# Will this change to a Trainium2 kernel pass its check?

The kernel runs 3 model parts in a row (falcon, hunyuan, whisper) on the 8 cores of one Trainium2 chip. It is written with Tile and Bass and kept as a source tree under src/, which a build step joins into one file. The check builds it, runs it in the instruction-level simulator with the race detector on, and compares the outputs with a reference. The source before the change passes.

## The change

~~~diff
--- a/src/common/layout.py
+++ b/src/common/layout.py
@@ -36,7 +36,7 @@
     wmod345=R0, p=R4, cpt=R4 + 4096, mix2=R4 + 7168, mix2T=R4 + 9984, q2=R4 + 12096, x2b=R4 + 13632, csq=R4 + 15744,
     qc=R5, cT=R5 + 3072, x2rows=R5 + 5184, rall=R5 + 8000, x2tok=R5 + 11072, cAll=R3,
     w_up=R1, part=R1 + 16896, w_down=R0, gate=R0 + 16896, hid=R0 + 22528,
-    t4=R4, o=R4 + 5632, xb=R4 + 7168, u3=R4 + 17856, recv=R2, outg=R2 + 16896,
+    t4=R4, o=R4 + 5632, xb=R4 + 7168, u3=R4 + 17856, recv0=R1 + 25344, outg0=R1 + 28160, recv=R2, outg=R2 + 16896,
 )
 EARLY = [(E1, R2 - 1568), (E2, E3)]
 HUNYUAN_KEPT = [(E3, SHARED[0])]
@@ -47,7 +47,7 @@
     xot=(1, 2), mxt=(3,), acc=(0, 1, 2),
     cacc=(0, 1), cs=(3, 4, 7, 3, 0, 1, 4, 7), css=(2,), ctp=(5,), cpv=(6,), m2t=(2,), coacc=(0, 1, 7),
     mean=(3,), var=(4,), gps=(6, 7, 6), bps=(5,), xps=(6, 7),
-    up=(0, 1, 2, 3, 4, 5), dn=(0, 1, 2, 3, 4, 0, 1, 2, 3, 4, 0, 1, 2, 3, 4, 0, 1, 0),
+    up=(0, 1, 2, 3, 4, 5), dn=(6, 7, 6, 0, 1, 2) + (0, 1) * 6,
 )
 WHISPER = dict(
     mem0=R2, mem1=R2 + 2560, mem2=R2 + 5120,
@@ -55,7 +55,7 @@
 )
 WHISPER_EARLY = [(E1, R2), (E2, E3), (R4 + 9280, R4 + 17856)]
 WHISPER_BESIDE = [(R3, E2), (R1 + 7680, R1 + 16896), (R5, R5 + 11072), (R4 + 17856, R0), (R0 + 31744, R5),
-                  (R1 + 25344, R3), (R0 + 16896, R0 + 22528)]
+                  (R0 + 16896, R0 + 22528), (R2 + 16896, R2 + 19712)]
 WHISPER_BEHIND = [(R1 + 16896, R1 + 25344), (R0 + 26368, R0 + 31744), (R0 + 12800, R0 + 16896), (R4, R4 + 9280),
                   (R2 + 12800, R2 + 16896), (R2 + 19712, R1)]
 WHISPER_KEPT = WHISPER_BESIDE + WHISPER_BEHIND
@@ -90,10 +90,11 @@
     ffn = _of(HUNYUAN, w_up=16896, part=8448, w_down=16896, gate=5632, hid=9216, t4=6336, xb=2112, u3=4608,
               recv=33792, cAll=16896, rall=3072, x2tok=2112)
     _apart("whisper's first weights beside hunyuan's ffn", ffn + HUNYUAN_KEPT + WHISPER_EARLY)
-    down = _of(HUNYUAN, part=8448, w_down=16896, hid=9216, t4=5632, o=2112, recv=33792, x2tok=2112)
+    down = _of(HUNYUAN, part=8448, w_down=16896, hid=9216, t4=5632, o=2112, recv0=5632, recv=16896, x2tok=2112)
+    down.append((R2 + 19712, R2 + 33792))
     down += _of(WHISPER, memT=7680)
     _apart("whisper's first stages beside hunyuan's down projection", down + HUNYUAN_KEPT + WHISPER_EARLY + WHISPER_BESIDE)
     late = _of(WHISPER, memT=7680, w_up=12800, w_down=12800, w_coO=2560, w_coC=1280)
-    outg = (HUNYUAN["outg"], HUNYUAN["outg"] + 2816)
+    outg = (HUNYUAN["outg0"], HUNYUAN["outg0"] + 2816)
     _apart("whisper's x beside its own tiles", late + WHISPER_KEPT + WHISPER_EARLY + [outg])
 
--- a/src/hunyuan/ffn.py
+++ b/src/hunyuan/ffn.py
@@ -63,7 +63,7 @@
             copy(nc, ACT, part[:, cols], d)
             if cols.stop == D:
                 how = dict(rearrange="R p (S n) -> S p R n", sizes={"n": SL})
-                k.exchange.broadcast(k.recv[tt][:], part[:], "down", **how)
+                k.exchange.broadcast(k.recv[tt][:], part[:], "down" if tt else "sent", **how)
         return out
     def tile(self, tt):
         with self.k.nc.named_scope(f"down_tile{tt}"):
@@ -79,7 +79,7 @@
             nc.vector.tensor_tensor(t4[:, 1, :], t4[:, 0, :], k.gsl[:], ALU.mult)
             nc.vector.tensor_tensor(o[:], t4[:, 1, :], k.x2tok[:, tt, :], ALU.add)
             if tt == 0:
-                k.outg[tt].share(k.exchange, o[:], "down")
+                k.outg[tt].share(k.exchange, o[:], "sent")
                 k.outg[tt].store(nc.sync, k.out[block(tt), :])
             else:
                 k.outg[tt].to_rank0(k.exchange, o[:], own=True, group="down")
--- a/src/hunyuan/plan.py
+++ b/src/hunyuan/plan.py
@@ -65,7 +65,9 @@
     k.rall = k.at("rall", [128, 8, OWN], F32)
     k.x2tok = k.at("x2tok", [128, NT, SL], BF)
     k.cAll = [k.at("cAll", [128, 8, KT, HALF], BF, plus=8448 * hf) for hf in range(2)]
-    k.exchange.open(Block([k.m345, *k.cAll, k.rall, k.x2tok], 7))
+    k.recv = [k.at("recv0", [128, 8, SL], BF)]
+    k.outg = [Rows(k.at("outg0", [128, 8, SL], BF))]
+    k.exchange.open(Block([k.m345, *k.cAll, k.rall, k.x2tok, k.recv[0], k.outg[0]], 9))
     k.x2T = k.xpT
     alloc_cross(k)
     q2 = [cq_group(k, 0)]
@@ -106,7 +108,7 @@
     turn_mix2(k, 8, KT)
     warm_pe(k, 1, 4)
     co_part(k, accs, 8, KT)
-def ffn_up(k, meanwhile, load_next):
+def ffn_up(k, down, meanwhile, load_next):
     nc = k.nc
     centre(k)
     meanwhile[0]()
@@ -129,10 +131,16 @@
     own_gate(k)
     load_next()
     up_first(k, {4: lambda: residual_rows(k)})
-    for ht in range(HT):
-        up_second(k, ht)
+    up_second(k, 0)
+    up_second(k, 1)
+    down.tile(0)
+    up_second(k, 2)
+    up_second(k, 3)
+    up_second(k, 4)
+    down.finish(0)
+    up_second(k, 5)
 def down_tiles(k):
-    k.recv = [k.at("recv", [128, 8, SL], BF, plus=2816 * i) for i in range(NT)]
-    k.outg = [Rows(k.at("outg", [128, 8, SL], BF, plus=2816 * i)) for i in range(NT)]
-    return [*k.recv, *k.outg]
+    k.recv += [k.at("recv", [128, 8, SL], BF, plus=2816 * i) for i in range(1, NT)]
+    k.outg += [Rows(k.at("outg", [128, 8, SL], BF, plus=2816 * i)) for i in range(1, NT)]
+    return [*k.recv[1:], *k.outg[1:]]
 
--- a/src/schedule.py
+++ b/src/schedule.py
@@ -24,12 +24,12 @@
     hunyuan.to_x1(h)
     hunyuan.to_x2(h, lambda: load_ahead(w))
     pieces = [lambda: turn_ahead(w, 0), lambda: [turn_ahead(w, f) for f in (1, 2)]]
-    hunyuan.ffn_up(h, pieces, load_next=lambda: load_whisper(w))
+    down = Down(h)
+    hunyuan.ffn_up(h, down, pieces, load_next=lambda: load_whisper(w))
     tiles = [*hunyuan.down_tiles(h), *whisper.receive_tiles(w)]
-    program.exchange.open(Block(tiles, 13 + 20))
+    program.exchange.open(Block(tiles, 11 + 20))
     whisper.take_rows(w, h.outg[0])
     whisper.start(w)
-    down = Down(h)
     whisper.to_x1(w, down)
     whisper.to_cross_mix(w, down)
     whisper.to_output(w)
--- a/src/whisper/plan.py
+++ b/src/whisper/plan.py
@@ -48,75 +48,71 @@
     k.bg = background(k)
     k.bg.units.update(down.units)
     run, warm = k.bg.run, lambda n, bank=4: keep_warm(k, n, bank)
-    down.tile(0)
     down.tile(1)
     k.lnA, out = feature_columns(k, k.rowsA, "lnA", "lnA", F32)
     out()
     qkv_bias(k)
-    down.finish(0)
     load_rest(k)
-    down.tile(2)
-    down.finish(1)
     more_constants(k)
-    down.tile(3)
     ln1_normalize(k)
-    run("D40 D41")
+    run("D20 D21")
     ln1_transpose(k)
-    run("D42")
+    run("D22")
     out = residual_columns(k)
     project_qkv(k, 0)
     project_qkv(k, 1)
     out()
-    down.finish(2)
+    down.finish(1)
     evacuate_qk(k)
     swap_c(k)
     project_qkv(k, 2)
     self_transposes(k)
-    run("k_bias K00")
+    run("D30")
     self_scores(k, 0)
     self_scores(k, 1)
     evacuate_v(k)
-    run("K01 D50")
+    run("D31 D32")
     self_softmax(k, 0)
     self_softmax(k, 1)
     self_mix_transpose(k, (0, 1))
     self_mix(k, (0, 1))
     gather_mixO(k)
-    run("D51 K10")
+    run("D40 D41")
+    down.finish(2)
     self_transposes_c(k)
-    run("D52")
+    run("D42")
     self_scores(k, 2)
-    run("K11 M0")
+    run("D50")
     self_softmax(k, 2)
-    run("K20")
+    run("D51")
     self_mix_transpose(k, (2,))
     self_mix(k, (2,))
     gather_mixC(k)
     row_tables(k)
     late_constants(k)
-    run("K21 T30 T31")
+    run("D52 k_bias K00 K01")
     down.finish(3)
     down.store(1, 2, 3)
-    run("own K30")
+    run("own K10")
     k.res1 = residual(k, k.xb, 4, 0, "res1")
-    o_projection(k, lambda: run("K31"), lambda: run("T40"))
+    o_projection(k, lambda: run("K11"), lambda: run("M0"))
 def to_cross_mix(k, down):
     bg, run, warm = k.bg, k.bg.run, lambda n, bank: keep_warm(k, n, bank)
-    run("norms T41")
+    run("norms K20")
     down.finish(4)
-    run("M2 K40")
+    run("T30 K21")
     fold_cq(k)
     down.finish(5)
     down.store(4, 5)
     bg.loads += late_weights(k)
-    run("K41 T50")
+    run("T31 T40")
     spread_cq(k)
-    run("T51")
+    run("K30 K31 M2")
     swap_k(k, 0, 4)
     down.settle()
-    run("v_bias K50")
+    run("T41 T50 T51")
     cross_q(k)
-    run("K51 M4", load=False)
+    run("K40 K41 K50 K51 M4 v_bias", load=False)
     swap_cq(k)
     cross_q_tiles(k)
     bg.settle()
~~~

## Review

The diff moves the first down tile into ffn_up, adds recv0 and outg0 at new offsets, and uses an exchange group named sent. What does src/common/layout.py place beside those offsets?

~~~text
$ cat -n src/common/layout.py | sed -n '1,80p'
1	KB = 1024
2	END = 207 * KB + 512
3	SHARED = (209920, END)
4	FALCON = dict(
5	    w_up0=0, w_up1=16 * KB,
6	    x_late=0,
7	    h_in=16 * KB,
8	    w_o=32 * KB,
9	    mix_in=48 * KB,
10	    outbuf=32 * KB,
11	    own=76 * KB,
12	    h2=64 * KB,
13	    x2=80 * KB,
14	    mix_src=88 * KB,
15	    x=92 * KB, xn=100 * KB, h=108 * KB, w_qkv=124 * KB, v=148 * KB, ka=153 * KB, qa=161 * KB, pt=169 * KB,
16	    mix=181 * KB, junk=182 * KB,
17	    w_up2=92 * KB, w_up3=108 * KB, w_down1=124 * KB, w_down2=140 * KB, recv=156 * KB, part=168 * KB,
18	    rest=181 * KB,
19	)
20	FALCON_KEPT = [(189 * KB, SHARED[0])]
21	FALCON_BANKS = dict(acc=(0, 1), s0=(2,), s1=(3,), st=(4,), pv=(6, 7))
22	R4 = 0
23	R0 = R4 + 24640
24	R5 = R0 + 32768
25	E1 = R5 + 13824
26	R2 = E1 + 21440
27	R1 = R2 + 34144
28	R3 = R1 + 30976
29	E2 = R3 + 16896
30	E3 = E2 + 23904
31	HUNYUAN = dict(
32	    wmod01=R2, bm01r=R2 + 11264, wqkv=R2 + 16896, bqkvr=R2 + 28512, cond=R2 + 29568, hrows=R2 + 29920,
33	    bqkv=R2 - 1056, sq=R2 - 1568, ss=R2 - 1184, hT=R2, zn=R2 + 30048, wmod2=R3 + 9856, z=R3 + 5632,
34	    w_o=R1, w_cq=R0, w_co=R2, qT=R4, kT=R4 + 3072, V=R4 + 6144, pt=R4 + 8288, mix=R4 + 22112,
35	    memx=R3, wckv=R5 + 8192,
36	    wmod345=R0, p=R4, cpt=R4 + 4096, mix2=R4 + 7168, mix2T=R4 + 9984, q2=R4 + 12096, x2b=R4 + 13632, csq=R4 + 15744,
37	    qc=R5, cT=R5 + 3072, x2rows=R5 + 5184, rall=R5 + 8000, x2tok=R5 + 11072, cAll=R3,
38	    w_up=R1, part=R1 + 16896, w_down=R0, gate=R0 + 16896, hid=R0 + 22528,
39	    t4=R4, o=R4 + 5632, xb=R4 + 7168, u3=R4 + 17856, recv=R2, outg=R2 + 16896,
40	)
41	EARLY = [(E1, R2 - 1568), (E2, E3)]
42	HUNYUAN_KEPT = [(E3, SHARED[0])]
43	HUNYUAN_BANKS = dict(
44	    condT=(5,), modps=(6, 7, 3), b01ps=(5,), bqkvps=(6,), turnh=(4,), turnv=(0,),
45	    tp=(4, 5, 6, 7),
46	    se=(0, 1, 2, 0, 1, 5), s=(0, 1), st=(2, 4), row=(7,), pv=(6,),
47	    xot=(1, 2), mxt=(3,), acc=(0, 1, 2),
48	    cacc=(0, 1), cs=(3, 4, 7, 3, 0, 1, 4, 7), css=(2,), ctp=(5,), cpv=(6,), m2t=(2,), coacc=(0, 1, 7),
49	    mean=(3,), var=(4,), gps=(6, 7, 6), bps=(5,), xps=(6, 7),
50	    up=(0, 1, 2, 3, 4, 5), dn=(0, 1, 2, 3, 4, 0, 1, 2, 3, 4, 0, 1, 2, 3, 4, 0, 1, 0),
51	)
52	WHISPER = dict(
53	    mem0=R2, mem1=R2 + 2560, mem2=R2 + 5120,
54	    memT=R1, w_up=R0, w_down=R2, w_coO=R0 + 22528, w_coC=R0 + 25088,
55	)
56	WHISPER_EARLY = [(E1, R2), (E2, E3), (R4 + 9280, R4 + 17856)]
57	WHISPER_BESIDE = [(R3, E2), (R1 + 7680, R1 + 16896), (R5, R5 + 11072), (R4 + 17856, R0), (R0 + 31744, R5),
58	                  (R1 + 25344, R3), (R0 + 16896, R0 + 22528)]
59	WHISPER_BEHIND = [(R1 + 16896, R1 + 25344), (R0 + 26368, R0 + 31744), (R0 + 12800, R0 + 16896), (R4, R4 + 9280),
60	                  (R2 + 12800, R2 + 16896), (R2 + 19712, R1)]
61	WHISPER_KEPT = WHISPER_BESIDE + WHISPER_BEHIND
62	WHISPER_BANKS = dict(
63	    lnA=(5,), hT=(7, 5), b_qkv=(2,), xres=(3,), qk=(6,), v=(7,),
64	    qkT=(5,), qkcT=(7,), s=(6, 5, 7), sPT=(6,), smix=(5,),
65	    ahead=(2, 0, 1), memT=(0, 1), kv=(2, 3, 4), kv_late=(6, 7),
66	    x=(5, 6), gram=(7,),
67	    cqrows=(0,), cqgb=(5,), cq=(7,), cqT=(7,), cqcT=(5,),
68	    cs=(0, 3), PT=(0, 3, 1, 4), norm=(0,), co=(2,), coc=(5,),
69	    upgb=(4,), x2t=(7,), up=(0, 1, 2, 3, 4), dn=(7, 5, 0), ln3=(6,), red=(4,),
70	)
71	def _apart(what, spans):
72	    spans = sorted(spans)
73	    for (_, end), (start, _) in zip(spans, spans[1:]):
74	        assert end <= start, (what, end, start)
75	def _of(places, **sizes):
76	    return [(places[key], places[key] + size) for key, size in sizes.items()]
77	def check():
78	    for kept in (FALCON_KEPT, HUNYUAN_KEPT + EARLY, WHISPER_KEPT + WHISPER_EARLY):
79	        _apart("spans of a layer", kept + [SHARED])
80	    down = _of(FALCON, w_up0=32 * KB, outbuf=32 * KB, h2=12 * KB, own=3 * KB, x2=8 * KB, w_down1=32 * KB,
~~~

recv0 would sit at R1 plus 25344 and outg0 at R1 plus 28160, ending at R3; check was cut after line 80. What does src/hunyuan/plan.py allocate and run, in which order?

~~~text
$ cat -n src/hunyuan/plan.py | sed -n '1,80p'
1	from src.common.base import ACTF, ALU, BF, F32, block
2	from src.common.evacuate import spread
3	from src.common.exchange import Block
4	from src.common.handover import Rows
5	from src.common.weights import Weight, rows_apart
6	from src.hunyuan.attention import self_attention
7	from src.hunyuan.config import D, E, H, HALF, HID, HT, KT, M_TXT, NT, OWN, SL
8	from src.hunyuan.context import warm_pe
9	from src.hunyuan.cross import (
10	    alloc_cross, co_part, cq_group, cq_norm, cross_scores, cross_turn, cross_values, text_share, turn_mix2,
11	)
12	from src.hunyuan.ffn import alloc_ffn, prepare_up, up_first, up_second
13	from src.hunyuan.mod import mod_finish, mod_matvec, plan_wmod
14	from src.hunyuan.norm2 import centre, deviation, gate_rows, own_gate, residual_rows, split_gate
15	from src.hunyuan.oproj import o_group, residual_base, square, turn_mix
16	from src.hunyuan.qkv import plan_wqkv
17	from src.hunyuan.vectors import plan_early_vectors, turn_vectors
18	def plan_first(k):
19	    k.wm01, plan_m01 = plan_wmod(k, "wmod01", 0, 22 * 128, pieces=2)
20	    vectors = plan_early_vectors(k)
21	    plan = [vectors[0:2], plan_m01[0:1], plan_m01[1:2], plan_m01[2:], vectors[2:], plan_wqkv(k)]
22	    return 3.0, lambda: k.stream.section("hunyuan", plan)
23	def take_rows(k, outbuf, stored):
24	    k.x = [outbuf[t // 2].view(D, 4 * (t % 2), 4) for t in range(NT)]
25	    k.x_stored = stored
26	def open_first(k, outbuf):
27	    k.Kall = k.keep("Kall", [128, 8, 2, M_TXT], BF, "early")
28	    k.Vall = k.keep("Vall", [128, 8, 2, 2, E + 1], BF, "early")
29	    k.mixg = [k.keep(f"mixg{hf}", [HALF, 8, SL], BF, "early") for hf in range(2)]
30	    k.m2, k.m345 = (k.keep(f"mall{n}", [128, 8, n]) for n in (11, 33))
31	    k.exchange.open(Block([k.m2, k.Kall, k.Vall, *k.mixg, outbuf], 7))
32	    text_share(k)
33	def to_self_attention(k):
34	    k.cols = [block(j) for j in range(33)]
35	    part2 = k.keep("part2", [128, 11])
36	    def second():
37	        mod_matvec(k, k.wm2, k.cols[0:KT], part2[:])
38	        k.exchange.broadcast(k.m2[:], part2[:], "sent", repeat="R p t -> S p R t")
39	    self_attention(k, second, lambda: turn_vectors(k))
40	def load_w_co(k, store):
41	    k.stream.after_arrival("w_co", [], k.mixg[1][:])
42	    store()
43	    k.wco = square(k, "w_co", rows_apart)
44	    k.stream.section("w_co", [k.wco.loads()])
45	def to_x1(k):
46	    nc = k.nc
47	    nc.scalar.preload_act_table_set("natural_log_exp_and_others")
48	    k.xpT = k.keep("xpT", [128, KT, OWN])
49	    k.x1T = k.keep("x1T", [128, KT, OWN], F32, "early")
50	    k.x1b = k.keep("x1b", [128, KT, OWN], BF, "early")
51	    k.mixT = k.keep("mixT", [128, KT, OWN], BF, "early")
52	    k.u = k.ring("u", [128, 4, OWN], F32, 2, "early")
53	    mod_finish(k, k.m2[:], k.modT[:, 0:KT], k.vecT[:, 0:KT])
54	    residual_base(k)
55	    turn_mix(k, 0)
56	    turn_mix(k, 1)
57	    for g in range(0, KT, 4):
58	        o_group(k, g)
59	def to_x2(k, load_next):
60	    nc = k.nc
61	    k.rstd = k.keep("rstd", [128, OWN])
62	    k.qc = k.at("qc", [E, H, OWN], BF)
63	    k.cT = k.at("cT", [128, 2, KT, HALF], BF)
64	    k.x2rows = k.at("x2rows", [OWN, D], BF)
65	    k.rall = k.at("rall", [128, 8, OWN], F32)
66	    k.x2tok = k.at("x2tok", [128, NT, SL], BF)
67	    k.cAll = [k.at("cAll", [128, 8, KT, HALF], BF, plus=8448 * hf) for hf in range(2)]
68	    k.exchange.open(Block([k.m345, *k.cAll, k.rall, k.x2tok], 7))
69	    k.x2T = k.xpT
70	    alloc_cross(k)
71	    q2 = [cq_group(k, 0)]
72	    b0 = k.vcol["b_co"]
73	    nc.vector.tensor_tensor(k.x1T[:], k.x1T[:], spread(k.vecT[:, b0:b0 + KT], OWN), ALU.add)
74	    q2.append(cq_group(k, 1))
75	    cq_norm(k, 0, q2[0])
76	    q2.append(cq_group(k, 2))
77	    cq_norm(k, 1, q2[1])
78	    p, pt = [cross_scores(k, 0)], []
79	    q2.append(cq_group(k, 3))
80	    cq_norm(k, 2, q2[2])
~~~

The layout lines did not yet show who fills the tiles beside recv0. What is the rest of src/hunyuan/plan.py, including ffn_up and down_tiles?

~~~text
$ cat -n src/hunyuan/plan.py | sed -n '81,140p'
81	    p.append(cross_scores(k, 1))
82	    pt.append(cross_turn(k, 0, p[0]))
83	    wm345, plan_m345 = plan_wmod(k, "wmod345", 33 * 128, 33 * 128)
84	    k.wup = Weight(k, "w_up", rows_apart(k.ins["w_up"]), KT, HID, 3)
85	    k.stream.after_arrival("wm345", [*plan_m345, *k.wup.loads()], k.Vall[:])
86	    p.append(cross_scores(k, 2))
87	    cross_values(k, 0, pt[0])
88	    cq_norm(k, 3, q2[3])
89	    pt.append(cross_turn(k, 1, p[1]))
90	    p.append(cross_scores(k, 3))
91	    cross_values(k, 1, pt[1])
92	    pt.append(cross_turn(k, 2, p[2]))
93	    warm_pe(k, 2, 2)
94	    turn_mix2(k, 0, 5)
95	    cross_values(k, 2, pt[2])
96	    pt.append(cross_turn(k, 3, p[3]))
97	    accs = [k.bank("coacc", [128, 4, OWN], F32) for _ in range(3)]
98	    co_part(k, accs, 0, 5)
99	    load_next()
100	    cross_values(k, 3, pt[3])
101	    turn_mix2(k, 5, 8)
102	    part345 = k.keep("part345", [128, 33])
103	    mod_matvec(k, wm345, k.cols, part345[:])
104	    k.exchange.broadcast(k.m345[:], part345[:], "sent", repeat="R p t -> S p R t")
105	    co_part(k, accs, 5, 8)
106	    turn_mix2(k, 8, KT)
107	    warm_pe(k, 1, 4)
108	    co_part(k, accs, 8, KT)
109	def ffn_up(k, meanwhile, load_next):
110	    nc = k.nc
111	    centre(k)
112	    meanwhile[0]()
113	    for k0, k1 in ((0, 3), (3, KT)):
114	        k.exchange.broadcast(k.cAll[0][:, :, k0:k1, :], k.cT[:, 0, k0:k1, :], "sent", repeat="R p m t -> S p R m t")
115	    deviation(k)
116	    k.exchange.broadcast(k.rall[:], k.rstd[:], "sent", repeat="R p t -> S p R t")
117	    k.exchange.broadcast(k.cAll[1][:], k.cT[:, 1, :, :], "sent", repeat="R p m t -> S p R m t")
118	    k.wdn = Weight(k, "w_down", rows_apart(k.ins["w_down"]), HT, D, 2)
119	    k.stream.after_arrival("w_down", k.wdn.loads(), k.rall[:])
120	    nc.scalar.preload_act_table(ACTF.Gelu_apprx_tanh)
121	    alloc_ffn(k)
122	    mod_finish(k, k.m345[:, :, 0:2 * KT], k.modT[:, KT:3 * KT], k.vecT[:, KT:3 * KT])
123	    prepare_up(k, 0, KT)
124	    mod_finish(k, k.m345[:, :, 2 * KT:3 * KT], k.modT[:, 3 * KT:4 * KT], k.vecT[:, 3 * KT:4 * KT])
125	    split_gate(k)
126	    meanwhile[1]()
127	    for g in (0, 4, 8):
128	        gate_rows(k, g)
129	    own_gate(k)
130	    load_next()
131	    up_first(k, {4: lambda: residual_rows(k)})
132	    for ht in range(HT):
133	        up_second(k, ht)
134	def down_tiles(k):
135	    k.recv = [k.at("recv", [128, 8, SL], BF, plus=2816 * i) for i in range(NT)]
136	    k.outg = [Rows(k.at("outg", [128, 8, SL], BF, plus=2816 * i)) for i in range(NT)]
137	    return [*k.recv, *k.outg]
~~~

The diff changes the group name in src/hunyuan/ffn.py. How do up_second, Down.tile and Down.finish use banks, hid, part, t4, o and recv?

~~~text
$ cat -n src/hunyuan/ffn.py | sed -n '1,80p'
1	from src.common.base import ALU, AXX, BF, ENG, F32, block
2	from src.common.evacuate import ACT, copy, gelu, hi_lo
3	from src.common.ordering import scoped
4	from src.common.tensor import accumulate
5	from src.common.topology import arms
6	from src.hunyuan.config import D, HALF, HT, KT, NT, SL
7	def alloc_ffn(k):
8	    k.hid = k.at("hid", [128, HT, NT, 128], BF)
9	    k.u3 = k.ring("u3", [128, 8, HALF], F32, 3)
10	    k.t4 = k.ring("t4", [128, 4, SL], F32, 2)
11	    k.o = k.ring("o", [128, SL], BF, NT)
12	@scoped
13	def prepare_up(k, k0, k1):
14	    nc = k.nc
15	    if k0 == 0:
16	        s3 = k.s3 = k.keep("s3", [128, KT, 2], BF)
17	        hi_lo(nc, s3[:, :, 0], s3[:, :, 1], k.modT[:, KT:2 * KT])
18	        k.bps = k.bank("bps", [128, HT, 2], F32)
19	        k.bup = k.keep("bup", [128, HT])
20	    for kt in range(k0, k1):
21	        w, s, last = k.wup.row(kt), k.s3[:, kt, :], kt == KT - 1
22	        accumulate(nc, [(k.bps[:, ht, :], w[:, block(ht)], s, ht == 0 and kt == 0, last) for ht in range(HT)])
23	        nc.vector.tensor_scalar(k.wup.row(kt), k.wup.row(kt), k.modT[:, 2 * KT + kt:2 * KT + kt + 1], None, ALU.mult)
24	    if k1 == KT:
25	        nc.vector.tensor_reduce(k.bup[:], k.bps[:], AXX, ALU.add)
26	        nc.vector.tensor_tensor(k.bup[:], k.bup[:], k.vecT[:, k.vcol["b_up"]:k.vcol["b_up"] + HT], ALU.add)
27	def up_matmul(k, up, hf, ht, kts=None):
28	    k.wup.stationary(k.nc, up[:], lambda kt: k.cAll[hf][:, :, kt, :], block(ht), kts)
29	def up_finish(k, up, hf, ht):
30	    nc = k.nc
31	    u = k.u3.next()
32	    nc.vector.tensor_tensor(u[:], up[:], k.rall[:, :, HALF * hf:HALF * hf + HALF], ALU.mult)
33	    dst = k.hid[:, ht, 3 * hf:3 * hf + 3, :].rearrange("p i (r j) -> p r i j", r=8)
34	    gelu(nc, dst, u[:].rearrange("p r (i j) -> p r i j", j=16), k.bup[:, ht:ht + 1])
35	@scoped
36	def up_first(k, meanwhile):
37	    ups = [k.bank("up", [128, 8, HALF], F32) for ht in range(HT)]
38	    for kt in range(KT):
39	        for ht in range(HT):
40	            up_matmul(k, ups[ht], 0, ht, [kt])
41	        if kt in meanwhile:
42	            meanwhile[kt]()
43	    for ht in range(HT):
44	        up_finish(k, ups[ht], 0, ht)
45	@scoped
46	def up_second(k, ht):
47	    up = k.bank("up", [128, 8, HALF], F32)
48	    up_matmul(k, up, 1, ht)
49	    up_finish(k, up, 1, ht)
50	class Down:
51	    def __init__(self, k):
52	        self.k, self.parts = k, {}
53	        self.units = {f"D{tt}{c}": (lambda tt=tt, c=c: self.chunk(tt, c)) for tt in range(NT) for c in range(3)}
54	    def chunk(self, tt, c):
55	        k, nc = self.k, self.k.nc
56	        if c == 0:
57	            at = ("part", 2816 * tt) if tt < 3 else ("recv", 2816 * (tt - 3))
58	            self.parts[tt] = k.at(at[0], [128, D], BF, "part", plus=at[1])
59	        part, cols = self.parts[tt], slice(512 * c, min(512 * c + 512, D))
60	        d = k.bank("dn", [128, 512], F32)[:, 0:cols.stop - cols.start]
61	        k.wdn.moving(nc, d, lambda ht: k.hid[:, ht, tt, :], cols)
62	        def out():
63	            copy(nc, ACT, part[:, cols], d)
64	            if cols.stop == D:
65	                how = dict(rearrange="R p (S n) -> S p R n", sizes={"n": SL})
66	                k.exchange.broadcast(k.recv[tt][:], part[:], "down", **how)
67	        return out
68	    def tile(self, tt):
69	        with self.k.nc.named_scope(f"down_tile{tt}"):
70	            for c in range(3):
71	                self.chunk(tt, c)()
72	    def finish(self, tt):
73	        k, nc = self.k, self.k.nc
74	        with nc.named_scope(f"down_finish{tt}"):
75	            r, o, t4 = k.recv[tt], k.o.next(), k.t4.next()
76	            nc.vector.tensor_tensor(t4[:], r[:, 0:4, :], r[:, 4:8, :], ALU.add)
77	            nc.vector.tensor_tensor(t4[:, 0:2, :], t4[:, 0:2, :], t4[:, 2:4, :], ALU.add)
78	            nc.vector.tensor_tensor(t4[:, 0, :], t4[:, 0, :], t4[:, 1, :], ALU.add)
79	            nc.vector.tensor_tensor(t4[:, 1, :], t4[:, 0, :], k.gsl[:], ALU.mult)
80	            nc.vector.tensor_tensor(o[:], t4[:, 1, :], k.x2tok[:, tt, :], ALU.add)
~~~

The group named sent is new to Down. Where in src is the word sent?

~~~text
$ grep -rnE '"sent"|"down"|exchange\.|class Exchange|\.open\(|\.settle\(|\.close\(' src
src/hunyuan/cross.py:41:    k.exchange.broadcast(k.Kall[0:E], k.kc[0:E], "sent", repeat="R p h k -> S p R h k")
src/hunyuan/cross.py:42:    k.exchange.broadcast(k.Vall[:], k.vc[:], "sent", repeat="R p t h e -> S p R t h e")
src/hunyuan/norm2.py:54:    k.exchange.broadcast(k.x2tok[:], k.x2rows[:], "sent", rearrange="R (t j) (S n) -> S (R j) t n", sizes={"j": 16, "n": SL})
src/hunyuan/plan.py:31:    k.exchange.open(Block([k.m2, k.Kall, k.Vall, *k.mixg, outbuf], 7))
src/hunyuan/plan.py:38:        k.exchange.broadcast(k.m2[:], part2[:], "sent", repeat="R p t -> S p R t")
src/hunyuan/plan.py:68:    k.exchange.open(Block([k.m345, *k.cAll, k.rall, k.x2tok], 7))
src/hunyuan/plan.py:104:    k.exchange.broadcast(k.m345[:], part345[:], "sent", repeat="R p t -> S p R t")
src/hunyuan/plan.py:114:        k.exchange.broadcast(k.cAll[0][:, :, k0:k1, :], k.cT[:, 0, k0:k1, :], "sent", repeat="R p m t -> S p R m t")
src/hunyuan/plan.py:116:    k.exchange.broadcast(k.rall[:], k.rstd[:], "sent", repeat="R p t -> S p R t")
src/hunyuan/plan.py:117:    k.exchange.broadcast(k.cAll[1][:], k.cT[:, 1, :, :], "sent", repeat="R p m t -> S p R m t")
src/hunyuan/attention.py:66:        k.exchange.broadcast(k.mixg[hf][:], k.units[2 * hf]["mix"][:], "sent", alone=hf == 1,
src/hunyuan/ffn.py:66:                k.exchange.broadcast(k.recv[tt][:], part[:], "down", **how)
src/hunyuan/ffn.py:82:                k.outg[tt].share(k.exchange, o[:], "down")
src/hunyuan/ffn.py:85:                k.outg[tt].to_rank0(k.exchange, o[:], own=True, group="down")
src/hunyuan/ffn.py:87:        self.k.exchange.settle("down")
src/hunyuan/ahead.py:36:    gather = lambda: k.exchange.broadcast(k.m01[:], part01[:], "all", repeat="R p t -> S p R t")
src/hunyuan/ahead.py:58:    settled = f.settle("settle_parts", "all", f.copied[3, 3], 9.0, 8.5)
src/hunyuan/ahead.py:67:        a = at(f"turn{g}", "pe", 0.55, lambda g=g, tp=tp: text_turn(k, g, tp.open()), [loaded, memory], 59, opens="tp")
src/hunyuan/ahead.py:73:        a = at(f"kv{i}", "pe", 1.45, lambda i=i, kv=kv: text_kv(k, i, kv.open()), turned, 59, opens="tp")
src/hunyuan/ahead.py:78:    a = at("gain", "pe", 0.3, lambda: text_gain(k, tq.open()), normed, 59, opens="tp")
src/hunyuan/ahead.py:114:            qkv_matmul(k, tt, qk.open(), vv.open())
src/hunyuan/ahead.py:127:        e = at("turn", "pe", 0.3, lambda tq=tq, cell=cell: qk_turn(k, cell["zn"], tq.open()), [d], 52, opens="tp")
src/hunyuan/ahead.py:132:            scores = lambda u=u, i=i, s=s: scores_of(k, k.units[u], i, keys, s.open())
src/whisper/cross_attn.py:44:    k.exchange.pair(moves, "local")
src/whisper/cross_attn.py:145:    k.exchange.broadcast(k.CO[:], k.cmixO[:], "local", repeat="R p t -> S p R t")
src/whisper/cross_attn.py:146:    k.exchange.broadcast(k.CM[:], k.cmixC[:], "local", repeat="R p t -> S p R t")
src/whisper/mlp.py:95:    k.drain.run("down", [k.hid, k.w_down.chunks[0][0]], last)
src/whisper/mlp.py:98:    k.exchange.broadcast(k.Y3[:], src, "local", rearrange="R (S s) f -> S (R s) f", sizes=dict(s=16))
src/whisper/project.py:63:    k.exchange.broadcast(ST[:], st[:], "local", repeat="R t c -> S t R c")
src/whisper/project.py:64:    k.mark[name + "s"] = k.exchange.cc.last_trigger
src/whisper/project.py:70:    k.exchange.broadcast(
src/whisper/plan.py:116:    down.settle()
src/whisper/plan.py:122:    bg.settle()
src/whisper/plan.py:127:    bg.settle()
src/whisper/plan.py:134:        bg.settle()
src/whisper/plan.py:166:    k.exchange.settle("local")
src/whisper/self_attn.py:42:    k.exchange.pair(moves, "local")
src/whisper/self_attn.py:110:    k.exchange.broadcast(k.MO[:], k.mixO[:], "local", repeat="R p t -> S p R t")
src/whisper/self_attn.py:112:    k.exchange.broadcast(k.MC[:], k.mixC[:], "local", repeat="R (s q) t -> S (R s) q t", sizes=dict(s=16, q=2))
src/whisper/background.py:86:    k.exchange.pair(moves, "local")
(74 lines in all)
~~~

The group sent already carries traffic in src/hunyuan, and the counts 7 and 13 + 20 are arguments of Block. How does src/common/exchange.py count, wait and open a Block?

~~~text
$ cat -n src/common/exchange.py | sed -n '1,80p'
1	from concourse import bass
2	from contextlib import ExitStack
3	from typing import NamedTuple, Sequence
4	from src.common.base import CHIP, NC
5	from src.common.topology import address_of, arms, mask_of, reaching
6	class Block(NamedTuple):
7	    tiles: list
8	    slots: int
9	class Move(NamedTuple):
10	    lanes: Sequence
11	    pieces: list
12	    @staticmethod
13	    def of(lanes, src, to):
14	        return Move(lanes, [(src, to)])
15	def arrivals(plan, rank):
16	    moves = [move for sender in range(NC) for move in plan(sender)]
17	    return sum(len(m.lanes) for m in moves if any(to == rank for _, dsts in m.pieces for to, _ in dsts))
18	class Group:
19	    def __init__(self, slot):
20	        self.slot, self.due, self.sources = slot, dict.fromkeys(range(NC), 0), {r: [] for r in range(NC)}
21	    def sent(self, rank, count, aps):
22	        self.due[rank] += count
23	        self.sources[rank] += aps
24	class Exchange:
25	    def __init__(self, tc, stack):
26	        self.tc, self.nc = tc, tc.nc
27	        self.cc = self.block = None
28	        stack.push(self._leave)
29	    def _leave(self, failed, *_):
30	        if failed is None:
31	            self.close()
32	    def open(self, block):
33	        self.close()
34	        self.block = ExitStack()
35	        opened = self.tc.collective(replica_groups=CHIP, sems=block.slots, shared_outs=[t[:] for t in block.tiles])
36	        self.cc = self.block.enter_context(opened)
37	        self.slots, self.groups = list(self.cc.sems), {}
38	    def close(self):
39	        if self.block is not None:
40	            for name in self.groups:
41	                self.settle(name)
42	            self.block.close()
43	        self.block = None
44	    def slot(self):
45	        return self.slots.pop(0)
46	    def _group(self, name):
47	        if name is None:
48	            return None, {}
49	        if name not in self.groups:
50	            self.groups[name] = Group(self.slot())
51	        return self.groups[name], dict(local_sem=self.groups[name].slot)
52	    def broadcast(self, out, src, group=None, alone=False, **pattern):
53	        slot = self.slot()
54	        group, local = self._group(group)
55	        count = self.cc.remote_dma_broadcast_einops(out, src, remote_sem=slot, **pattern, **local)
56	        for rank in range(NC) if group else ():
57	            group.sent(rank, self.nc.gpsimd.remote_dma_broadcast_local_sem_inc, [src])
58	        self.cc.wait_inc(slot, count, acquire=[out], block_collective=alone)
59	    def send(self, slot, plan, group=None, then=None, engines=()):
60	        group, local = self._group(group)
61	        seen = set()
62	        for arm, rank in arms(self.tc, *engines):
63	            taken, moves, sources = 0, [], []
64	            for lanes, pieces in plan(rank):
65	                mask = mask_of(lanes)
66	                assert not mask & taken, (rank, lanes)
67	                taken |= mask
68	                aimed = []
69	                for src, dsts in pieces:
70	                    to = [(dst, address_of(arm, core, lanes)) for core, dst in dsts]
71	                    aimed.append(([src], [bass.Dst(dst, rid=pa.rid, pnc=pa.pnc, write_sem=slot.sem) for dst, pa in to]))
72	                    sources.append(src)
73	                if len(aimed) == 1:
74	                    moves.append(bass.RemoteDMATransfer(dma_engine_mask=mask, srcs=aimed[0][0], dsts=aimed[0][1]))
75	                else:
76	                    how = dict(pieces=aimed, alu_op=bass.HOSTGEN_ALU_COPY)
77	                    moves.append(bass.RemoteDMATransfer(dma_engine_mask=mask, **how))
78	            if moves:
79	                self.cc.remote_dma_fused(moves, **local)
80	            if rank not in seen and group:
~~~

Block counts, as printed: the first block needs one slot for sent, m345 one, cAll three, rall one, x2tok one, now recv0 and outg0 two, which is 9. The check in src/common/layout.py was read to line 80 only. Which spans does it hold apart in the rest?

~~~text
$ cat -n src/common/layout.py | sed -n '80,110p'
80	    down = _of(FALCON, w_up0=32 * KB, outbuf=32 * KB, h2=12 * KB, own=3 * KB, x2=8 * KB, w_down1=32 * KB,
81	               recv=24 * KB, rest=8 * KB)
82	    first = _of(HUNYUAN, wmod01=11264, bm01r=5632, wqkv=11616, bqkvr=1056, cond=352, hrows=192, bqkv=1056, sq=384, ss=128)
83	    _apart("hunyuan's first weights beside falcon's down phase", down + FALCON_KEPT + first)
84	    x = [(FALCON["outbuf"], FALCON["outbuf"] + 24 * KB)]
85	    x.append((FALCON["outbuf"] + 24 * KB, FALCON["outbuf"] + 32 * KB))
86	    norm = _of(HUNYUAN, hT=16896, zn=4096, z=4224, memx=4096, wmod2=5632, w_o=30976, wckv=5632, qT=8288)
87	    first = [span for span in first if span[1] <= R2 + 29920]
88	    first = [span for span in first if span[0] >= R2 + 16896 or span[1] <= R2]
89	    _apart("hunyuan's x beside its first stages", x + norm + first + EARLY + HUNYUAN_KEPT)
90	    ffn = _of(HUNYUAN, w_up=16896, part=8448, w_down=16896, gate=5632, hid=9216, t4=6336, xb=2112, u3=4608,
91	              recv=33792, cAll=16896, rall=3072, x2tok=2112)
92	    _apart("whisper's first weights beside hunyuan's ffn", ffn + HUNYUAN_KEPT + WHISPER_EARLY)
93	    down = _of(HUNYUAN, part=8448, w_down=16896, hid=9216, t4=5632, o=2112, recv=33792, x2tok=2112)
94	    down += _of(WHISPER, memT=7680)
95	    _apart("whisper's first stages beside hunyuan's down projection", down + HUNYUAN_KEPT + WHISPER_EARLY + WHISPER_BESIDE)
96	    late = _of(WHISPER, memT=7680, w_up=12800, w_down=12800, w_coO=2560, w_coC=1280)
97	    outg = (HUNYUAN["outg"], HUNYUAN["outg"] + 2816)
98	    _apart("whisper's x beside its own tiles", late + WHISPER_KEPT + WHISPER_EARLY + [outg])
~~~

The order of the background units changed in the diff. How does src/whisper/background.py define K, T and M?

~~~text
$ cat -n src/whisper/background.py | sed -n '1,80p'
1	from src.common.base import ALU, BF, F32, block
2	from src.common.evacuate import ACT, DVE, copy, shift
3	from src.common.planner import Background
4	from src.whisper.config import HF, NF, NK
5	from src.whisper.frames import AHEAD, alloc_frames, turn_frames
6	from src.whisper.vectors import vector_units
7	def background(k):
8	    clash = lambda pending, name: pending[:1] == "T" and name[0] not in "TD" and pending[1] == name[1]
9	    return Background(k.stream, kv_units(k), clash, lambda: k.last)
10	def kv_units(k):
11	    nc = k.nc
12	    alloc_frames(k)
13	    k.kn = k.keep("kn", [128, 2 * HF], BF)
14	    k.vn = k.keep("vn", [128, NF, 320], BF)
15	    k.b_ckf = k.keep("b_ckf", [128, 3])
16	    k.kv = "kv"
17	    def transpose(f, half):
18	        def unit():
19	            pt = k.bank("memT", [128, 5, 128], BF)
20	            dst = turn_frames(k, f, half, pt)
21	            return lambda: copy(nc, (DVE, ACT)[half], dst, pt[:])
22	        return unit
23	    def k_heads(f, n):
24	        cell = {}
25	        dst, bias = k.kn[:, block(NF * n + f)], k.b_ckf[:, n : n + 1]
26	        cols = slice(192 * n, 192 * n + 128)
27	        def multiply(half):
28	            of_mem = lambda a: k.memT[f][:, a, :]
29	            k.last = k.w_ck.stationary(nc, cell["ps"][:], of_mem, cols, range(5 * half, 5 * half + 5))
30	        def first():
31	            cell["ps"] = k.bank(k.kv, [128, 128], F32)
32	            multiply(0)
33	        def second():
34	            multiply(1)
35	            ps = cell["ps"]
36	            return lambda: shift(nc, (DVE, ACT)[n], dst, ps[:], bias)
37	        def whole():
38	            first()
39	            return second()
40	        return first, second, whole
41	    def k_middle(f):
42	        def unit():
43	            ps = k.bank(k.kv, [128, 128], F32)
44	            for a in range(NK):
45	                for b in range(2):
46	                    nc.tensor.matmul(
47	                        ps[64 * b : 64 * b + 64, :], lhsT=k.w_ck.row(a)[:, 128:192], rhs=k.memT[f + b][:, a, :],
48	                        start=a == 0, stop=a == NK - 1,
49	                    )
50	            def out():
51	                for b in range(2):
52	                    half = slice(64 * b, 64 * b + 64)
53	                    shift(nc, ACT, k.kco[0:64, block(f + b)], ps[half, :], k.b_ckf[half, 2:3])
54	            return out
55	        return unit
56	    def v_block(f):
57	        cell = {}
58	        def first():
59	            cell["ps"] = ps = k.bank(k.kv, [128, 320], F32)
60	            k.last = k.w_cv.moving(nc, ps[:], lambda a: k.memT[f][:, a, :], ts=range(0, 5))
61	        def second():
62	            ps = cell["ps"]
63	            k.last = k.w_cv.moving(nc, ps[:], lambda a: k.memT[f][:, a, :], ts=range(5, NK))
64	            return lambda: nc.vector.tensor_tensor(out=k.vn[:, f, :], in0=ps[:], in1=k.b_cvb[:], op=ALU.add)
65	        return [first, second]
66	    k_bias, norms, own, v_bias = vector_units(k)
67	    units = dict(k_bias=k_bias, norms=norms, own=own, v_bias=v_bias)
68	    for f in range(NF):
69	        v = v_block(f)
70	        for n in range(2):
71	            if f >= AHEAD:
72	                units[f"T{f}{n}"] = transpose(f, n)
73	            for part, unit in zip(("a", "b", ""), k_heads(f, n)):
74	                units[f"K{f}{n}{part}"] = unit
75	            units[f"V{f}{n}"] = v[n]
76	        if f % 2 == 0:
77	            units[f"M{f}"] = k_middle(f)
78	    return units
79	def swap_k(k, lo, hi):
80	    at = block(lo, hi - lo)
~~~

Units with pending copies hold PSUM banks, and dn now alternates banks 0 and 1 from its seventh entry on. How does Background in src/common/planner.py hold and flush the copies that run leaves?

~~~text
$ cat -n src/common/planner.py | sed -n '85,160p'
85	                users.setdefault(d, []).append(o)
86	            if pending:
87	                waits[o] = len(pending)
88	            else:
89	                avail.append(o)
90	        self.ops = []
91	        while avail:
92	            o, eng, start = self._pick(avail)
93	            avail.remove(o)
94	            for tag in o.opens:
95	                turn = self.turn[tag]
96	                held[o, tag], self.slots[tag][turn] = turn, None
97	                self.turn[tag] = (turn + 1) % len(self.slots[tag])
98	            cost, emit = o.ways[eng]
99	            o.engine, o.end = eng, start + cost
100	            self.clock[eng] = o.end
101	            self.log.append((start, o.end, eng, o.name))
102	            o.last = emit()
103	            if o.pace:
104	                wait_for(self.tc, o.last, o.pace.last, "pacing")
105	            for opener, tag in o.closes:
106	                assert (opener, tag) in held, f"planner: {o.name} closes {opener.name}, which holds no bank"
107	                self.slots[tag][held.pop((opener, tag))] = o.end + SEM_US
108	            for u in users.get(o, ()):
109	                waits[u] -= 1
110	                if not waits[u]:
111	                    del waits[u]
112	                    avail.append(u)
113	        assert not waits, "planner: unreachable ops, such as " + next(iter(waits)).name
114	def in_order(words, jobs):
115	    for word in words.split():
116	        jobs[word[0]](*map(int, word[1:]))
117	class Background:
118	    def __init__(self, stream, units, clash, mark):
119	        self.stream, self.units, self.clash, self.mark = stream, units, clash, mark
120	        self.evacuate, self.pending = None, ""
121	        self.loads = []
122	    def run(self, names, load=True):
123	        for name in names.split():
124	            assert not self.clash(self.pending, name), (self.pending, name)
125	            after = self.units.pop(name)()
126	            self.settle()
127	            self.evacuate, self.pending = after, name
128	            if self.loads and load:
129	                self.stream.behind([self.loads.pop(0)], self.mark())
130	    def settle(self):
131	        if self.evacuate:
132	            self.evacuate()
133	        self.evacuate, self.pending = None, ""
~~~

Background.run leaves the newest copy pending until the next unit, so after run of K30 K31 M2 the copy of M2 into kco is still pending when swap_k(k, 0, 4) comes. Does swap_k read kco of frames 2 and 3 or settle first?

~~~text
$ cat -n src/whisper/background.py | sed -n '79,125p'
79	def swap_k(k, lo, hi):
80	    at = block(lo, hi - lo)
81	    def moves(par):
82	        other = (1 - par) * NF
83	        return [
84	            (1, [(k.kx[:, at], k.kn[:, block(other + lo, hi - lo)]), (k.kcr[0:64, at], k.kco[0:64, at])])
85	        ]
86	    k.exchange.pair(moves, "local")
87	def swap_v(k, lo, hi):
88	    tiles = range(lo, hi)
89	    def moves(par):
90	        own, other = (0, 192) if par == 0 else (192, 0)
91	        to_sibling = [(k.vr[:, f, 0:128], k.vn[:, f, other : other + 128]) for f in tiles]
92	        to_sibling += [(k.vr[:, f, 128:192], k.vn[:, f, 128:192]) for f in tiles]
93	        return [(1, to_sibling), (0, [(k.vo[:, f, :], k.vn[:, f, own : own + 128]) for f in tiles])]
94	    k.exchange.pair(moves, "local")
~~~

The copies of M2 write kco rows 0 to 63 at the blocks of frames 2 and 3. Where in src is kco written, cleared or read?

~~~text
$ grep -rnE '\bkco\b|\bkcr\b|\.first\b|memset' src
src/hunyuan/cross.py:38:    k.nc.vector.memset(k.vc[:, :, :, E:E + 1], 1.0)
src/hunyuan/vectors.py:59:        nc.vector.memset(k.gk[:], 1.0)
src/hunyuan/mod.py:26:    nc.vector.memset(t[:], 0.0)
src/hunyuan/qkv.py:77:        nc.vector.memset(zn[:, :, E:128], 0.0)
src/hunyuan/qkv.py:78:        nc.vector.memset(zn[:, 2:4, 96:97], 1.0)
src/hunyuan/qkv.py:79:    nc.vector.memset(k.V[:, :, :, E:E + 1], 1.0)
src/whisper/cross_attn.py:74:            parts = [((k.QA, k.QB)[j], k.kn[:, bass.ds(k.k_at + at, hi - lo)]), (k.QC, k.kco[:, at : at + hi - lo])]
src/whisper/cross_attn.py:76:            parts = [((k.QA, k.QB)[j], k.kx[:, at : at + hi - lo]), (k.QC, k.kcr[:, at : at + hi - lo])]
src/whisper/mlp.py:107:    for ap in k.first:
src/whisper/plan.py:27:    k.kco = k.keep("kco", [128, HF], BF)
src/whisper/plan.py:28:    k.kcr = k.keep("kcr", [128, HF], BF)
src/whisper/plan.py:39:        k.qkc_in, k.cqc, k.MO, k.MC, k.X1, k.kx, k.kcr, k.vr, k.vo, k.CO, k.CM, k.X2, k.ST1, k.ST2, k.Y3, k.OUT,
src/whisper/plan.py:41:    k.first += [t[:] for t in shared if t is not k.OUT]
src/whisper/vectors.py:11:    nc.gpsimd.memset(k.mask[:], 0.0)
src/whisper/vectors.py:14:    nc.vector.memset(k.second[:, 0:1], 0.0)
src/whisper/vectors.py:15:    nc.vector.memset(k.second[:, 1:2], 1.0)
src/whisper/vectors.py:19:        nc.vector.memset(t[:], 0.0)
src/whisper/vectors.py:31:    for t in (k.kco, k.kcr):
src/whisper/vectors.py:32:        k.nc.gpsimd.memset(t[64:128, :], 0.0)
src/whisper/vectors.py:33:    k.mark["cleared"] = k.nc.gpsimd.memset(k.OUT[:], 0.0)
src/whisper/vectors.py:39:    nc.gpsimd.memset(k.sel[:], 1.0)
src/whisper/vectors.py:40:    nc.gpsimd.memset(k.tok[:], 0.0)
src/whisper/vectors.py:41:    nc.gpsimd.memset(k.tokC[:], 0.0)
src/whisper/loads.py:24:    k.first += [load.tile[:] for load in [*w_qkv, *k.w_ck.loads(), *k.w_cq.loads(), *k.w_cv.loads()]]
src/whisper/loads.py:28:    k.first += [tile[:] for tile in (k.w_oO, *k.mem.values())]
src/whisper/background.py:53:                    shift(nc, ACT, k.kco[0:64, block(f + b)], ps[half, :], k.b_ckf[half, 2:3])
src/whisper/background.py:84:            (1, [(k.kx[:, at], k.kn[:, block(other + lo, hi - lo)]), (k.kcr[0:64, at], k.kco[0:64, at])])
src/whisper/context.py:12:        self.first = []
src/whisper/context.py:15:        self.first.append(tile[:])
src/common/constants.py:10:        nc.gpsimd.memset(t[:], 0.0)
src/common/constants.py:17:            engine.memset(self.tiles[name][:], value)
src/falcon/down.py:66:    k.nc.vector.memset(k.outbuf[NS - 1][:], 0.0)
src/falcon/constants.py:66:        return lambda: nc.gpsimd.memset(k.ka[:, n // 4, n // 2 % 2, n % 2 * T // 2 : (n % 2 + 1) * T // 2], 0.0)
src/falcon/constants.py:91:        nc.gpsimd.memset(k.mask_t[:], 0.0)
src/falcon/constants.py:94:        nc.gpsimd.memset(k.mask_q[:], 0.0)
src/falcon/constants.py:98:            nc.vector.memset(mc[:], 0.0)
src/falcon/qkv.py:19:    k.op("v_ones", {"dve": (0.1, lambda: nc.vector.memset(k.v[:, :, :, DH], 1.0))}, prio=0)
~~~

swap_k at line 84 sends kco rows 0 to 63 of frames 0 to 3, with no settle inside, so the pending M2 copy of line 53 comes later; vectors.py line 32 clears rows 64 to 127 of kco. How do the libraries treat a read of unwritten bytes?

~~~text
$ grep -rnE '[Uu]ninit|unwritten|never written|not written|before (it is|being|any) writ|poison|stale read|read.before.write' lib/concourse
(library or docs, not printed)
~~~

In lib/concourse/timeline_sim.py, line 176, the field check_uninitialized_reads of CoreConfig has the default True. Whether remote DMA sources or reused bytes are covered stays open. What will the check report for swap_k sending kco before the pending M2 copy?

## Verdict

1. The change runs down tile 0 inside ffn_up, moves recv0 and outg0 to R1+25344..R3, and reorders the background units.
2. Slots close: the first block needs sent 1, m345 1, cAll 3, rall 1, x2tok 1, recv0 1, outg0 1 = 9; the second needs down 1, five broadcasts and five sends = 11, plus 20.
3. Memory: w_o (layout.py 86) covered these bytes; o_group ends in to_x1, before the block opens in to_x2. part 4 and part 5 reuse recv 1 and recv 2 after finish(1) and finish(2).
4. Tile 0 reads hid of the first half, made by up_first.
5. Banks: Background.run (planner.py 125-127) leaves one copy pending, so dn banks 0 and 1 suffice.
6. The heaviest risk is that pending copy. Before, M2 was followed by K40, which settled it before swap_k(k, 0, 4). Now "K30 K31 M2" stands directly before swap_k(k, 0, 4). Its line 84 sends kco[0:64] of frames 0 to 3 without settling. The copy of line 53 for frames 2 and 3 comes only with T41. vectors.py 32 clears rows 64 to 127 alone, so the send reads unwritten bytes.
7. Still open: whether the later copy is reported first as a race with the send, and collective opening and closing in the library. Unwritten bytes weigh most.

Forecast: bad read.

## The check

~~~text
tile_stack_falcon_hunyuan_whisper.py: 52 modules, 3563 lines
E   concourse.bass_interp.WorkerFailure: Worker process crashed during simulation: 3 (exit code 1), 4 (exit code 1), 5 (exit code 1), 7 (exit code 1), 8 (exit code 1)
E   Worker 3 raised RuntimeError: Attempt to read data for sbuf tensor kco_724_13360 (id: 422) accessed memory that's potentially conflicting with
E     - cAll_557_11907 (debug: Some(OpDebugInfo(OpDebugInfoData { op_name: None, tensorizer_id: None, filename: Some("tile_stack_falcon_hunyuan_whisper.py"), lineno: Some(136), bass_funcname: Some("common_arena__Arena.tile"), kernel_name: Some("test_tile_stack_falcon_hunyuan_whisper:timed_kernel"), 
E    [len(self.mem_ids) = 534]
E   caused by RuntimeError: in instruction I-17208: OpDebugInfo(OpDebugInfoData { op_name: None, tensorizer_id: None, filename: Some("tile_stack_falcon_hunyuan_whisper.py"), lineno: Some(391), bass_funcname: Some("common_exchange__Exchange.send"), kernel_name: Some("test_tile_stack_falcon_hunyuan_whisper:timed_kernel"), 
E   (The other workers' errors are in this exception's `raised`, and on stderr.)
1 failed
~~~

## Finding the cause

The search had left open whether remote DMA sources are covered; the failed run answers yes, since Exchange.send read kco bytes last written through cAll. Which exact lines surround swap_k(k, 0, 4) now, and does anything settle the M2 copy before it?

~~~text
$ cat -n src/whisper/plan.py | sed -n '84,126p'
84	    self_scores(k, 2)
85	    run("D50")
86	    self_softmax(k, 2)
87	    run("D51")
88	    self_mix_transpose(k, (2,))
89	    self_mix(k, (2,))
90	    gather_mixC(k)
91	    row_tables(k)
92	    late_constants(k)
93	    run("D52 k_bias K00 K01")
94	    down.finish(3)
95	    down.store(1, 2, 3)
96	    run("own K10")
97	    k.res1 = residual(k, k.xb, 4, 0, "res1")
98	    o_projection(k, lambda: run("K11"), lambda: run("M0"))
99	def to_cross_mix(k, down):
100	    bg, run, warm = k.bg, k.bg.run, lambda n, bank: keep_warm(k, n, bank)
101	    run("norms K20")
102	    down.finish(4)
103	    run("T30 K21")
104	    fold_cq(k)
105	    down.finish(5)
106	    down.store(4, 5)
107	    bg.loads += late_weights(k)
108	    run("T31 T40")
109	    spread_cq(k)
110	    run("K30 K31 M2")
111	    swap_k(k, 0, 4)
112	    down.settle()
113	    run("T41 T50 T51")
114	    cross_q(k)
115	    run("K40 K41 K50 K51 M4 v_bias", load=False)
116	    swap_cq(k)
117	    cross_q_tiles(k)
118	    bg.settle()
119	    swap_k(k, 4, 6)
120	    k.kv = "kv_late"
121	    k.res2 = residual(k, k.x1f, 5, 2, "res2", more=6)
122	    run("V00 V01 V10 V11")
123	    bg.settle()
124	    swap_v(k, 0, 2)
125	    cross_scores(k, 0)
126	    cross_qc_tile(k)
~~~

Lines 110 and 111 answer that nothing settles M2 before swap_k(k, 0, 4); lines 118 and 119 show the second swap with bg.settle() directly before it. Does the changed kernel pass once the pending copy is flushed at the first swap?

The message names a read of kco in Exchange.send whose bytes were last written through cAll, a Hunyuan tile at R3. Background.run (src/common/planner.py 122 to 127) settles the previous unit only after issuing the next, so the newest copy stays pending. The change made line 110 of src/whisper/plan.py run("K30 K31 M2") with swap_k(k, 0, 4) on line 111. swap_k (background.py line 84) sends kco[0:64] of frames 0 to 3. The copy of M2 (line 53), which fills frames 2 and 3, was emitted only after T41 of line 113 was issued, so the send read old bytes of cAll. Before the change K40 followed M2 in the same run and settled it.

~~~diff
--- a/src/whisper/plan.py
+++ b/src/whisper/plan.py
@@ -108,6 +108,7 @@
     run("T31 T40")
     spread_cq(k)
     run("K30 K31 M2")
+    bg.settle()
     swap_k(k, 0, 4)
     down.settle()
     run("T41 T50 T51")
~~~

The check will likely pass: M2's copy into kco of frames 2 and 3 is emitted before the send, so the send reads bytes written through kco. The load order stays the same, because settle takes no load from the list, and tile 0 stays inside ffn_up.

~~~text
tile_stack_falcon_hunyuan_whisper.py: 52 modules, 3564 lines
Relative error of output 0 in the simulator: 4.741e-03
Relative error of output 1 in the simulator: 5.486e-03
Relative error of output 2 in the simulator: 7.070e-03
1 passed
~~~

## Why

In src/common/planner.py, Background.run keeps the copy of its newest unit pending until the next unit has been issued or settle is called. The change put run("K30 K31 M2") directly before swap_k(k, 0, 4) in src/whisper/plan.py. M2's copy fills rows 0 to 63 of kco for frames 2 and 3, which swap_k sends, but it was emitted only after T41 had been issued. The check stopped in Exchange.send on a read of kco bytes last written through cAll. Adding only bg.settle() before that swap made the check pass, which bears out the mechanism.

In the failing order, swap_k was issued while a copy into bytes it sends was pending; in the two passing versions, those copies were emitted before each swap_k, either by a later unit or by bg.settle().

Read before the verdict: src/common/layout.py:1-80, src/hunyuan/plan.py:1-80, src/hunyuan/plan.py:81-140, src/hunyuan/ffn.py:1-80, src/common/exchange.py:1-80, src/common/layout.py:80-110, src/whisper/background.py:1-80, src/common/planner.py:85-160, src/whisper/background.py:79-125.
